# Will this change to a Trainium2 kernel pass its check?

The kernel runs 3 model parts in a row (jina, sd15, granite350) on the 8 cores of one Trainium2 chip. It is written with Tile and Bass and kept as a source tree under src/, which a build step joins into one file. The check builds it, runs it in the instruction-level simulator with the race detector on, and compares the outputs with a reference. The source before the change passes.

## The change

~~~diff
--- a/src/common/consts.py
+++ b/src/common/consts.py
@@ -9,27 +9,27 @@
     c = SimpleNamespace()
     c.eye, c.ones = r.place("eye", [128, 128]), r.place("ones", [128, 128])
     c.ramp = r.place("ramp", [128, 128], F32)
-    c.sign = r.place("sign", [128, 1], F32)
-    c.sign_row, c.own_row = r.place("sign_row", [1, 1], F32), r.place("own_row", [1, 4])
+    c.shift = r.place("shift", [128, 2], F32)
+    c.shift_row, c.own_row = r.place("shift_row", [1, 2], F32), r.place("own_row", [1, 5])
     c.eps = {e: r.place(f"eps{e}", [128, 1], F32) for e in (1e-05, 1e-06)}
     c.raw = [r.place(f"vec_raw{i}", [128, 128]) for i in range(2)]
     c.vec = [r.place(f"vec{i}", [128, 128], F32) for i in range(2)]
     return c
 def load_own(k):
     c = k.const
-    sign = k.nc.inline_tensor(np.array([[1.0], [-1.0]], np.float32), name="sign_table")
+    shift = k.nc.inline_tensor(np.array([[0.0, 1.0], [-1.0, 0.0]], np.float32), name="parity_table")
     k.stream.load("load_own", [
-        (c.sign_row, c.sign_row[:], sign[bass.ds(k.parity, 1), :]), (c.own_row, c.own_row[:, 0:3], k.ins["jina_slope"][:].unsqueeze(0)),
+        (c.shift_row, c.shift_row[:], shift[bass.ds(k.parity, 1), :]), (c.own_row, c.own_row[:, 0:3], k.ins["jina_slope"][:].unsqueeze(0)),
     ])
 def spread_own(k, bank):
     c, slope = k.const, k.jina.slope
-    with Section(k, "own", c.sign_row, c.own_row, c.ones, c.sign, slope, bank) as s:
-        d = s.dve(k.dve.tensor_copy(out=c.own_row[:, 3:4], in_=c.sign_row[:]))
+    with Section(k, "own", c.shift_row, c.own_row, c.ones, c.shift, slope, bank) as s:
+        d = s.dve(k.dve.tensor_copy(out=c.own_row[:, 3:5], in_=c.shift_row[:]))
         k.pe.wait_ge(s.DVE, d)
-        n = s.pe(k.pe.matmul(bank[:, 0:4], lhsT=c.ones[0:1, :], rhs=c.own_row[:], start=True, stop=True))
+        n = s.pe(k.pe.matmul(bank[:, 0:5], lhsT=c.ones[0:1, :], rhs=c.own_row[:], start=True, stop=True))
         k.dve.wait_ge(s.PE, n)
         s.dve(k.dve.tensor_scalar(out=slope[:], in0=bank[:, 0:3], scalar1=-1.0, scalar2=None, op0=ALU.mult))
-        s.dve(k.dve.tensor_copy(out=c.sign[:], in_=bank[:, 3:4]))
+        s.dve(k.dve.tensor_copy(out=c.shift[:], in_=bank[:, 3:5]))
 def make(k):
     c = k.const
     with Section(k, "consts", *c.eps.values()) as s:
--- a/src/jina/attend.py
+++ b/src/jina/attend.py
@@ -4,12 +4,12 @@
 from src.common.section import Section
 ACT, ALU = mybir.ActivationFunctionType, mybir.AluOpType
 def gaps(k):
-    t = k.jina
-    with Section(k, "j_gaps", t.gap, k.const.sign) as s:
+    t, shift = k.jina, k.const.shift
+    with Section(k, "j_gaps", t.gap, shift) as s:
         n = s.pool(k.pool.iota(t.gap[:], [[0, 2], [2, 640]], base=-512, channel_multiplier=-2, allow_small_or_imprecise_dtypes=True))
         k.act.wait_ge(s.POOL, n)
-        s.act(k.act.activation(out=t.gap[:, 0, :], in_=t.gap[:, 0, :], func=ACT.Abs))
-        s.act(k.act.activation(out=t.gap[:, 1, :], in_=t.gap[:, 1, :], func=ACT.Abs, bias=k.const.sign[:]))
+        for i in range(2):
+            s.act(k.act.activation(out=t.gap[:, i, :], in_=t.gap[:, i, :], func=ACT.Abs, bias=shift[:, i : i + 1]))
 def biases(k):
     t = k.jina
     with Section(k, "j_bias", t.gap, t.slope, *t.bias) as s:
--- a/src/jina/load.py
+++ b/src/jina/load.py
@@ -8,9 +8,7 @@
 def positions(k):
     t = k.jina
     x = k.ins["jina_x"][:, :].rearrange("(s p two) f -> two s p f", two=2, p=128)
-    mine, other = (x[bass.ds(at, 1)][0] for at in (k.parity, k.sp.snap(1 - k.parity)))
-    slots = [(t.x[i], t.x[i][:], (mine if i < 3 else other)[i % 3]) for i in range(6)]
-    k.stream.load("j_load_x", slots)
+    k.stream.load("j_load_x", [(t.x[i], t.x[i][:], x[i // 3, i % 3]) for i in range(6)])
 def others(k):
     t = k.jina
     k.stream.load("j_load_wqv", [_weight(k, t.wq, "q"), _weight(k, t.wv, "v")])
--- a/src/jina/qkv.py
+++ b/src/jina/qkv.py
@@ -1,4 +1,4 @@
-from concourse import mybir
+from concourse import bass, mybir
 from src.common import mm, vectors
 from src.common.section import Section
 ACT, ALU = mybir.ActivationFunctionType, mybir.AluOpType
@@ -9,10 +9,10 @@
 def keys(k):
     t = k.jina
     with Section(k, "j_keys", t.x_t, t.wk, k.ps.P0) as s:
-        s.pe(_features(k, k.ps.P0, t.wk, 0, 128, 768))
+        s.pe(_keys(k, k.ps.P0, 0, 128))
 def project(k):
     t, ps = k.jina, k.ps
-    used = (t.x_t, t.wq, t.wk, t.wv, t.k_ab, t.k_c, t.q_ab, t.q_c, t.v, k.const.vec[0], ps.P0, ps.P1, ps.b4, ps.b5, ps.b6, ps.b7)
+    used = (t.x_t, t.wq, t.wk, t.k_ab, t.k_c, t.q_ab, t.q_c, k.const.vec[0], ps.P0, ps.P1, ps.b4, ps.b5)
     with Section(k, "j_qkv", *used) as s:
         _project(k, s)
 def _turn(k, s):
@@ -31,32 +31,37 @@
         else:
             k.dve.wait_ge(s.PE, n)
             free.append((s.DVE, s.dve(k.dve.tensor_copy(out=dst, in_=src))))
-def _features(k, ps, w, lo, hi, n):
+def _keys(k, ps, lo, hi):
     t = k.jina
-    for a in range(0, n, 512):
-        b = min(n, a + 512)
-        last = mm.acc(k, ps[0 : hi - lo, a:b], ((w[:, f, lo:hi], t.x_t[:, f, a:b]) for f in range(6)))
+    for a, b in ((0, 512), (512, 768)):
+        last = mm.acc(k, ps[0 : hi - lo, a:b], ((t.wk[:, f, lo:hi], t.x_t[:, f, a:b]) for f in range(6)))
     return last
+def _queries(k, ps, lo, hi):
+    t = k.jina
+    mine = bass.ds(k.pe_parity * 384, 384)
+    return mm.acc(k, ps[0 : hi - lo, 0:384], ((t.wq[:, f, lo:hi], t.x_t[:, f, mine]) for f in range(6)))
 def _project(k, s):
     t, ps = k.jina, k.ps
     col = lambda name, i, rows: vectors.column(k, name, i, rows)
     s.dve(k.dve.tensor_scalar(out=t.k_ab[:], in0=ps.P0[:, 0:768], scalar1=col("jina_b_k", 0, 128), scalar2=None, op0=ALU.add))
-    n = s.pe(_features(k, ps.b4, t.wq, 0, 128, 384))
+    n = s.pe(_queries(k, ps.b4, 0, 128))
     k.dve.wait_ge(s.PE, n)
-    q = s.dve(k.dve.tensor_scalar(out=t.q_ab[:], in0=ps.b4[:, 0:384], scalar1=col("jina_b_q", 0, 128), scalar2=0.125, op0=ALU.add, op1=ALU.mult))
-    n = s.pe(_features(k, ps.P1, t.wk, 128, 192, 768))
+    s.dve(k.dve.tensor_scalar(out=t.q_ab[:], in0=ps.b4[:, 0:384], scalar1=col("jina_b_q", 0, 128), scalar2=0.125, op0=ALU.add, op1=ALU.mult))
+    n = s.pe(_keys(k, ps.P1, 128, 192))
     k.act.wait_ge(s.PE, n)
     s.act(k.act.activation(out=t.k_c[:], in_=ps.P1[0:64, 0:768], func=ACT.Identity, bias=col("jina_b_k", 1, 64)))
-    n = s.pe(_features(k, ps.b5, t.wq, 128, 192, 384))
+    n = s.pe(_queries(k, ps.b5, 128, 192))
     k.dve.wait_ge(s.PE, n)
     s.dve(k.dve.tensor_scalar(out=t.q_c[:], in0=ps.b5[0:64, 0:384], scalar1=col("jina_b_q", 1, 64), scalar2=0.125, op0=ALU.add, op1=ALU.mult))
-    for i, bank in enumerate((ps.b6, ps.b7, ps.b4)):
-        if bank is ps.b4:
-            k.pe.wait_ge(s.DVE, q)
-        for j in range(2):
-            block = slice(128 * (2 * i + j), 128 * (2 * i + j) + 128)
-            last = mm.acc(k, bank[:, 192 * j : 192 * j + 192], ((t.x_t[:, f, block], t.wv[:, f, :]) for f in range(6)))
-        n = s.pe(last)
-        k.act.wait_ge(s.PE, n)
-        s.act(k.act.copy(out=t.v[:, 2 * i : 2 * i + 2, :].rearrange("p a c -> p (a c)"), in_=bank[:, 0:384]))
+def values(k):
+    t, ps = k.jina, k.ps
+    banks = (ps.b6, ps.b7, ps.b5)
+    with Section(k, "j_values", t.x_t, t.wv, t.v, *banks) as s:
+        for i, bank in enumerate(banks):
+            for j in range(2):
+                block = slice(128 * (2 * i + j), 128 * (2 * i + j) + 128)
+                last = mm.acc(k, bank[:, 192 * j : 192 * j + 192], ((t.x_t[:, f, block], t.wv[:, f, :]) for f in range(6)))
+            n = s.pe(last)
+            k.act.wait_ge(s.PE, n)
+            s.act(k.act.copy(out=t.v[:, 2 * i : 2 * i + 2, :].rearrange("p a c -> p (a c)"), in_=bank[:, 0:384]))
 
--- a/src/schedule.py
+++ b/src/schedule.py
@@ -48,9 +48,10 @@
     k.dve.memset(t.wo_c[64:128], 0.0)
     for p in (t.crit, t.rest):
         k.dve.memset(p.mix[:], 0.0)
+    k.pe_parity = k.pe.snap(k.pe.partition_id() & 1)
+    j_load.positions(k)
     k.pid = k.sp.partition_id()
     k.parity = k.sp.snap(k.pid & 1)
-    j_load.positions(k)
     consts.load_own(k)
     j_load.others(k)
     vectors.load(k, name(jina.VECTORS)[:3], "act")
@@ -88,6 +89,8 @@
             j_attend.scores(k, u[n + 1], pair[(n + 1) % 2])
         if n < 9:
             j_attend.weigh(k, u[n], pair[n % 2])
+        if n == 0:
+            j_qkv.values(k)
         if 1 <= n < 10:
             j_attend.invert(k, u[n - 1])
             j_attend.turn(k, u[n - 1])
@@ -113,14 +116,13 @@
     banks = (ps.b7[:], 0), (ps.P1[:, 0:512], 0), (ps.P1[:, 512:1024], 1)
     ffn.whole(k, j_mixer.net(k, crit), (ps.P1, ps.b6, ps.b7), banks, there)
     s_load.feed(k, there)
-    g_load.past_keys(k, 1, None)
     ffn.table(k, ffn.LOGS)
     exchange.scatter(k, crit.sums[:], crit.all[:])
     s_memory.make(k)
     exchange.gather(k, k.sd15.cross[:], k.sd15.pack[:], "side")
     vectors.make(k, 1, ps.b4)
     j_mixer.total(k, crit)
-    g_load.weights(k, "q", token.drop(k))
+    g_load.past_keys(k, 1, token.drop(k))
     _norm(k, j_mixer.job(k, crit, "m"), lambda: warm(k, ps.P1, 3, 512), lambda: None)
 def _sd15(k):
     t, ps, rest, crit = k.sd15, k.ps, k.jina.rest, k.jina.crit
@@ -134,39 +136,38 @@
     exchange.gather(k, rest.all[:], rest.x1_b[:].rearrange(FLAT), "side")
     s_own.residual(k, crit.y_t)
     s_own.scores(k)
-    g_load.weights(k, "kv", token.drop(k))
+    g_load.weights(k, "q", token.drop(k))
     turn(4)()
     s_own.values(k)
     exchange.scatter(k, sums, every)
     k.drip = ffn.drip(k, j_mixer.net(k, rest))
     ffn.table(k, ffn.TANH)
-    drip(9)()
+    drip(36)()
     ffn.table(k, ffn.LOGS)
     s_cross.total(k)
-    g_load.weights(k, "o", token.drop(k))
+    g_load.weights(k, "kvo", token.drop(k))
     norm.layer(k, s_cross.job(k, "c"))
     s_cross.add_bias(k, "sd15_b_co")
     s_cross.scores(k)
-    ffn.table(k, ffn.TANH)
-    drip(3)()
+    turn(2)()
     s_cross.values(k)
-    ffn.table(k, ffn.LOGS)
     s_cross.project(k)
-    g_keys.rotation(k)
     norm.layer(k, s_cross.job(k, "m"))
+    exchange.gather(k, every, t.h[:].rearrange(FLAT))
     rows_out.turn(k, crit.y_t, crit.y, 6, 32, ps.P0)
-    exchange.gather(k, every, t.h[:].rearrange(FLAT))
     rows_out.send(k, "j_crit", crit.y, 32, 768, k.outs[0][0:256, :])
     ffn.table(k, ffn.TANH)
     s_cross.add_bias(k, "sd15_b_down")
     j_mixer.add_bias(k, rest)
-    drip(12)()
+    drip(18)()
     there = token.new(k)
     ffn.whole(k, s_feed.net(k), (ps.P1, ps.b6, ps.b7), ((ps.b7[:], 0), (ps.P1[:, 0:512], 0), (ps.P1[:, 512:1024], 1)), there)
     g_load.past_values(k, 0, 3, there)
     exchange.scatter(k, sums, every)
-    drip(12)()
-    ffn.table(k, ffn.LOGS)
+    exchange.scatter(k, rest.sums[:], rest.all[:], "side")
+    ffn.table(k, ffn.LOGS)
+    g_keys.rotation(k)
+    _keys(k, 4, (ps.P0, 0), (ps.b4, 0), (ps.b5, 0))
     s_feed.total(k)
     g_load.past_values(k, 3, 4, token.drop(k))
     g_load.weights(k, ("gate", "up", "down"), None)
@@ -174,33 +175,27 @@
     t, ps, rest, crit = k.granite, k.ps, k.jina.rest, k.jina.crit
     every, sums = t.all[:, :, 0:128], t.sums[:, :, 0:128]
     g_project.start(k, k.sd15.y_t)
-    _keys(k, 2, (ps.P0, 0), (ps.b7, 0))
     norm.rms(k, g_project.job(k, "a"))
-    _keys(k, 2, (ps.P0, 0), (ps.b7, 0))
+    rows_out.turn(k, k.sd15.y_t, k.sd15.y, 5, 32, ps.P0)
+    rows_out.send(k, "s", k.sd15.y, 32, 640, k.outs[1][:, :])
     g_project.project(k)
-    _keys(k, 2, (ps.P0, 0), (ps.b7, 0))
-    _drip(k, 3)
     g_attend.scores(k)
-    _drip(k, 6)
+    j_mixer.total(k, rest)
     g_attend.weights(k)
-    _drip(k, 9)
-    exchange.scatter(k, rest.sums[:], rest.all[:], "side")
+    norm.center(k, j_mixer.job(k, rest, "m"))
     g_attend.values(k)
-    rows_out.turn(k, k.sd15.y_t, k.sd15.y, 5, 32, ps.P0)
+    norm.finish(k, j_mixer.job(k, rest, "m"))
     g_feed.out_project(k)
     norm.rms(k, g_project.job(k, "m"))
     exchange.gather(k, every, t.h[:].rearrange(FLAT))
-    rows_out.send(k, "s", k.sd15.y, 32, 640, k.outs[1][:, :])
-    ffn.table(k, ffn.TANH)
-    j_mixer.total(k, rest)
-    norm.center(k, j_mixer.job(k, rest, "m"))
+    ffn.table(k, ffn.TANH)
+    rows_out.turn(k, rest.y_t, rest.y, 6, 64, ps.P0)
+    rows_out.send(k, "j_rest", rest.y, 64, 768, k.outs[0][256:768, :])
+    warm(k, ps.b7, 4)
     ffn.whole(k, g_feed.net(k), (ps.P1, ps.b6, ps.b7), ((ps.b6[:], 0), (ps.b7[:], 0)))
     exchange.scatter(k, sums, every)
-    ffn.table(k, ffn.LOGS)
-    norm.finish(k, j_mixer.job(k, rest, "m"))
-    rows_out.turn(k, rest.y_t, rest.y, 6, 64, ps.P0)
+    warm(k, ps.P0, 5)
     g_feed.total(k)
     rows_out.turn(k, t.y_t, t.y, 8, 16, ps.P1)
     rows_out.send(k, "g", t.y, 16, 1024, k.outs[2][:, :], parity=False, stream=None)
-    rows_out.send(k, "j_rest", rest.y, 64, 768, k.outs[0][256:768, :])
 
~~~

## Review

The diff moves j_load.positions ahead of k.parity, moves wv projections into j_qkv.values, and reorders much of src/schedule.py. Which calls surround the moved lines in the first part of src/schedule.py as it stood?

~~~text
$ cat -n src/schedule.py | sed -n '28,107p'
28	    k.jina = j_plan.place(k.arena)
29	    k.sd15 = s_plan.place(k.arena, k.jina)
30	    k.granite = g_plan.place(k.arena, k.jina)
31	    k.vec_rows = vectors.table(jina.VECTORS, sd15.VECTORS + granite.VECTORS)
32	    with tc.manual_schedule():
33	        _begin(k)
34	        _jina(k)
35	        _sd15(k)
36	        _granite(k)
37	def _norm(k, job, gap, rest):
38	    norm.center(k, job)
39	    gap()
40	    norm.finish(k, job)
41	    rest()
42	def _begin(k):
43	    name = lambda layer: [n for n, _ in layer]
44	    t, ps = k.jina, k.ps
45	    j_load.keys(k)
46	    consts.make(k)
47	    k.dve.memset(k.sd15.wcq[:, :, 640:688], 0.0)
48	    k.dve.memset(t.wo_c[64:128], 0.0)
49	    for p in (t.crit, t.rest):
50	        k.dve.memset(p.mix[:], 0.0)
51	    k.pid = k.sp.partition_id()
52	    k.parity = k.sp.snap(k.pid & 1)
53	    j_load.positions(k)
54	    consts.load_own(k)
55	    j_load.others(k)
56	    vectors.load(k, name(jina.VECTORS)[:3], "act")
57	    ffn.table(k, ffn.LOGS)
58	    warm(k, ps.b7, 10)
59	    vectors.load(k, name(jina.VECTORS)[3:], "sp")
60	    j_qkv.turn(k)
61	    j_qkv.keys(k)
62	    consts.spread_own(k, ps.b6)
63	    j_attend.gaps(k)
64	    vectors.make(k, 0, ps.b7)
65	    j_load.own(k)
66	    s_load.memory(k)
67	    s_load.own(k, None)
68	    vectors.load(k, name(sd15.VECTORS + granite.VECTORS), "sp")
69	    g_keys.shift_table(k)
70	    s_load.cross(k, None)
71	    j_qkv.project(k)
72	    j_attend.biases(k)
73	    j_mixer.own_rows(k)
74	    g_load.past_keys(k, 0, None)
75	def _keys(k, n, *banks):
76	    for i in range(n):
77	        k.keys.send(banks[i % len(banks)])
78	def _drip(k, n):
79	    for _ in range(n):
80	        next(k.drip, None)
81	def _attention(k):
82	    crit, rest = k.jina.crit, k.jina.rest
83	    u = j_attend.units(crit, 0) + j_attend.units(rest, 3)
84	    pair = (k.ps.P0, k.ps.P1)
85	    j_attend.scores(k, u[0], pair[0])
86	    for n in range(11):
87	        if n < 8:
88	            j_attend.scores(k, u[n + 1], pair[(n + 1) % 2])
89	        if n < 9:
90	            j_attend.weigh(k, u[n], pair[n % 2])
91	        if 1 <= n < 10:
92	            j_attend.invert(k, u[n - 1])
93	            j_attend.turn(k, u[n - 1])
94	        if n >= 2:
95	            j_attend.mix(k, u[n - 2])
96	        if n == 4:
97	            exchange.scatter(k, crit.mix_in[:], crit.mix[:])
98	def _jina(k):
99	    t, ps = k.jina, k.ps
100	    crit, rest = t.crit, t.rest
101	    k.keys = g_keys.drip(k)
102	    next(k.keys)
103	    _attention(k)
104	    j_mixer.project(k, crit)
105	    _norm(k, j_mixer.job(k, crit, "a"), lambda: warm(k, ps.P1, 3, 512), lambda: warm(k, ps.P1, 2, 512))
106	    exchange.gather(k, crit.all[:], crit.x1_b[:].rearrange(FLAT))
107	    exchange.scatter(k, rest.mix_in[:], rest.mix[:], "side")
~~~

Lines 71 to 74 place j_qkv.project before g_load.past_keys(k, 0, None), while the diff puts values inside _attention, after that load; line 53 had positions behind parity. Hazard one: a granite load may now share bytes with live jina tiles. Where does src/jina/plan.py place x_t, wv, gap and the other tiles?

~~~text
$ cat -n src/jina/plan.py | sed -n '1,70p'
1	from types import SimpleNamespace
2	from src.common.arena import F32
3	from src.jina.config import CRIT, D, HIDDEN, REST, TILES
4	def place(arena):
5	    t = SimpleNamespace(crit=SimpleNamespace(part=CRIT), rest=SimpleNamespace(part=REST))
6	    _attention(t, arena.region("jina_attn"))
7	    w = arena.region("jina_weights")
8	    t.wo_ab, t.wo_c = (w.place(f"j_wo_{x}", [128, 4, D]) for x in ("ab", "c"))
9	    t.w_gate, t.w_up = (w.place(f"j_w_{x}", [128, TILES, HIDDEN]) for x in ("gate", "up"))
10	    t.w_down = w.place("j_w_down", [128, HIDDEN // 128, D])
11	    r = arena.region("jina_rows")
12	    for p in (t.crit, t.rest):
13	        _rows(p, r)
14	        _feed(p, r)
15	    t.xo = r.place("j_xo", [96, D])
16	    t.xo_t = r.place("j_xo_t", [128, TILES, 96], F32)
17	    t.y_s = r.place("s_y", [32, 640])
18	    return t
19	def _attention(t, r):
20	    t.x = [r.place(f"j_x{i}", [128, D]) for i in range(6)]
21	    t.x_t = r.place("j_x_t", [128, TILES, D])
22	    t.wq, t.wk, t.wv = (r.place(f"j_w{x}", [128, TILES, 192]) for x in "qkv")
23	    at = r.used
24	    t.gap = r.place("j_gap", [128, 2, 640], F32)
25	    after, r.used = r.used, at
26	    third = r.place("j_s2", [128, D], F32), r.place("j_p2", [128, D])
27	    r.used = after
28	    t.slope = r.place("j_slope", [128, 3], F32)
29	    t.bias = [r.place(f"j_bias{c}", [128, 2, 640], F32) for c in range(3)]
30	    t.k_ab, t.k_c = r.place("j_k_ab", [128, D]), r.place("j_k_c", [64, D])
31	    t.q_ab, t.q_c = r.place("j_q_ab", [128, 384]), r.place("j_q_c", [64, 384])
32	    t.v = r.place("j_v", [128, 6, 192])
33	    t.s = [*(r.place(f"j_s{i}", [128, D], F32) for i in range(2)), third[0]]
34	    t.p = [*(r.place(f"j_p{i}", [128, D]) for i in range(2)), third[1]]
35	    t.pt = [r.place(f"j_pt{i}", [128, D]) for i in range(2)]
36	    t.diag = [r.place(f"j_diag{i}", [128, 128]) for i in range(2)]
37	    t.low, t.sum, t.inv = ([r.place(f"j_{x}{i}", [128, 1], F32) for i in range(3)] for x in ("low", "sum", "inv"))
38	def _rows(p, r):
39	    n, rows = p.part.name, p.part.rows
40	    p.mix = r.place(f"j_mix_{n}", [128, 8, rows])
41	    p.mix_in = r.place(f"j_mix_in_{n}", [128, 8, rows])
42	    p.x1 = r.place(f"j_x1_{n}", [128, TILES, rows], F32)
43	    p.x1_b = r.place(f"j_x1_b_{n}", [128, TILES, rows])
44	    p.all = r.place(f"j_all_{n}", [128, 8, TILES * rows])
45	    p.sums = r.place(f"j_sums_{n}", [128, 8, TILES * rows])
46	    p.y_t = r.place(f"j_y_t_{n}", [128, TILES, rows])
47	    p.y = r.place(f"j_y_{n}", [rows, D])
48	    p.z, p.c, p.w = (r.place(f"j_{x}_{n}", [128, TILES, rows], F32) for x in "zcw")
49	    p.z_b, p.q = (r.place(f"j_{x}_{n}", [128, TILES, rows]) for x in ("z_b", "q"))
50	    p.r = r.place(f"j_r_{n}", [128, 2, rows], F32)
51	def _feed(p, r):
52	    n, rows = p.part.name, p.part.count
53	    p.scratch = r.used
54	    p.big = [[r.place(f"j_f{i}{j}_{n}", [128, rows], F32) for i in range(3)] for j in range(2 if rows == 256 else 1)]
55	    p.hid = [r.place(f"j_hid{m}_{n}", [128, rows]) for m in range(3)]
~~~

The listing of src/jina/plan.py stacks x, x_t, wq, wk, wv and gap in the region jina_attn; where that region starts is not shown yet. Line 30 of src/schedule.py places the granite tiles from k.arena and k.jina with g_plan.place. At which offsets do the granite tiles lie, and do they reuse bytes of jina tiles?

~~~text
$ cat -n src/granite/plan.py | sed -n '1,60p'
1	from types import SimpleNamespace
2	from src.common.arena import F32
3	from src.granite.config import B, D, HEADS, KV, PAIRS, TILES
4	def place(arena, jina):
5	    t = SimpleNamespace(all=jina.crit.all, sums=jina.crit.sums, big=jina.crit.big, hid=jina.crit.hid)
6	    t.wq = arena.region("granite_wq").place("g_wq", [128, TILES, D])
7	    w = arena.region("granite_wkv")
8	    t.wk, t.wv = (w.place(f"g_w{x}", [128, TILES, 256]) for x in "kv")
9	    f = arena.region("granite_feed")
10	    t.w_gate, t.w_up = (f.place(f"g_w_{x}", [128, TILES, 256]) for x in ("gate", "up"))
11	    t.w_down = f.place("g_w_down", [128, 2, D])
12	    past, keys, values = (arena.region(f"granite_{x}") for x in ("past", "keys", "values"))
13	    cut = lambda r, x: [r.place(f"g_{x}{i}", [128, PAIRS // 4, 128]) for i in range(4)]
14	    t.past = cut(past, "past")
15	    t.keys = cut(keys, "keys")
16	    t.values = cut(values, "values")
17	    t.wo = arena.region("granite_wo").place("g_wo", [128, TILES, D])
18	    r = arena.region("granite_rotation")
19	    t.rot, t.shift = r.place("g_rot", [128, 128]), r.place("g_shift", [128, 128], F32)
20	    t.q2 = r.place("g_q2", [128, 2, B, HEADS])
21	    _rows(t, arena.region("granite_rows"))
22	    return t
23	def _rows(t, r):
24	    t.x, t.w = (r.place(f"g_{x}", [128, TILES, B], F32) for x in "xw")
25	    t.q, t.h, t.mix, t.y_t = (r.place(f"g_{x}", [128, TILES, B]) for x in ("q", "h", "mix", "y_t"))
26	    t.r = r.place("g_r", [128, 2, B], F32)
27	    t.qkv = r.place("g_qkv", [128, 12, B])
28	    t.k_new, t.v_new = (r.place(f"g_{x}_new", [64, B, KV], F32) for x in "kv")
29	    t.prod = r.place("g_prod", [64, B * HEADS])
30	    t.st, t.pt = r.place("g_st", [128, 512]), r.place("g_pt", [128, 2, B, HEADS])
31	    t.diag = [r.place(f"g_diag{i}", [128, 128]) for i in range(2)]
32	    t.low, t.high = r.place("g_low", [128, 2], F32), r.place("g_high", [128, 2])
33	    t.p_new, t.inv, t.add, t.odd = (r.place(f"g_{x}", [64, B * HEADS], F32) for x in ("p_new", "inv", "add", "odd"))
34	    t.y = r.place("g_y", [B, D])
~~~

Lines 28 to 30 of src/schedule.py pass k.arena to the plans, and context lines of the diff import from src.common. Does src/common/arena.py tie tiles that share bytes to one another, or leave the order to the caller?

~~~text
$ cat -n src/common/arena.py | sed -n '1,60p'
1	from types import SimpleNamespace
2	from concourse import mybir
3	F32, BF16 = mybir.dt.float32, mybir.dt.bfloat16
4	SIZE = 212768
5	BANK = 512
6	KB = 1024
7	MAP = {
8	    "const": (0, 6),
9	    "jina_weights": (6, 27),
10	    "granite_feed": (6, 12),
11	    "tokens": (33, 0.25),
12	    "jina_rows": (33.25, 59.75),
13	    "jina_attn": (93, 66),
14	    "sd15_rows": (93, 6.25),
15	    "granite_past": (99.25, 16),
16	    "granite_wq": (119, 16),
17	    "granite_wo": (135, 16),
18	    "granite_wkv": (151, 8),
19	    "sd15_weights": (159, 31),
20	    "granite_values": (159, 16),
21	    "granite_rows": (176, 13),
22	    "granite_rotation": (206, 1.75),
23	    "granite_keys": (190, 16),
24	}
25	class Region:
26	    def __init__(self, arena, start, size):
27	        self.arena, self.start, self.size, self.used = arena, start, size, 0
28	    def place(self, name, shape, dtype=BF16):
29	        nbytes = 4 if dtype == F32 else 2
30	        for n in shape[1:]:
31	            nbytes *= n
32	        at = self.used
33	        self.used = -(-(at + nbytes) // 32) * 32
34	        assert self.used <= self.size, f"{name}: {self.used} bytes, the region has {self.size}"
35	        return self.arena.nc.alloc_sbuf_tensor_at(name, list(shape), dtype, offset=self.arena.base + self.start + at)
36	class Arena:
37	    def __init__(self, nc):
38	        self.nc = nc
39	        self.base = -(-nc.sbuf_base // 32) * 32
40	        nc.alloc_sbuf_tensor("arena", [128, SIZE], mybir.dt.uint8)
41	        self.ps = SimpleNamespace()
42	        for i in range(2):
43	            setattr(self.ps, f"P{i}", nc.alloc_psum_tensor(f"P{i}", [128, 2 * BANK], F32))
44	        for i in range(4, 8):
45	            setattr(self.ps, f"b{i}", nc.alloc_psum_tensor(f"b{i}", [128, BANK], F32))
46	        self.consts, self.tokens = self.region("const"), self.region("tokens")
47	    def region(self, name, skip=0):
48	        start, size = (int(n * KB) for n in MAP[name])
49	        assert start + size <= SIZE, name
50	        return Region(self, start + skip, size - skip)
~~~

By src/common/arena.py lines 13, 15 and 35 granite_past starts 6400 bytes into jina_attn (99.25 less 93 KB), and src/jina/plan.py lines 20 to 22 stack x, x_t, wq, wk and wv there; the file itself states no order between them. Which code defines past_keys, uses t.past, and fills or reads x_t and wv?

~~~text
$ grep -rnE 'past_keys|past_values|\.past\b|\.x_t\b|\bwv\b|^D\b|^D,|^PAIRS|PAIRS =|D, .*=|def (send|load|drip)\b' src
src/schedule.py:74:    g_load.past_keys(k, 0, None)
src/schedule.py:116:    g_load.past_keys(k, 1, None)
src/schedule.py:166:    g_load.past_values(k, 0, 3, there)
src/schedule.py:171:    g_load.past_values(k, 3, 4, token.drop(k))
src/common/rows_out.py:11:def send(k, name, y, rows, d, dst, parity=True, stream="side"):
src/common/stream.py:10:    def load(self, name, loads, queue="sp", after=None):
src/common/vectors.py:13:def load(k, names, queue):
src/common/ffn.py:89:def drip(k, net):
src/jina/config.py:2:D, TILES, HIDDEN, HEAD = 768, 6, 384, 64
src/jina/plan.py:21:    t.x_t = r.place("j_x_t", [128, TILES, D])
src/jina/plan.py:22:    t.wq, t.wk, t.wv = (r.place(f"j_w{x}", [128, TILES, 192]) for x in "qkv")
src/jina/load.py:5:    return w, w[:], k.ins[f"jina_w_{x}"][:, :].rearrange(TILED, p=128)
src/jina/load.py:16:    k.stream.load("j_load_wqv", [_weight(k, t.wq, "q"), _weight(k, t.wv, "v")])
src/jina/qkv.py:7:    with Section(k, "j_turn_x", *t.x, t.x_t, k.const.eye, k.ps.P0, k.ps.P1) as s:
src/jina/qkv.py:11:    with Section(k, "j_keys", t.x_t, t.wk, k.ps.P0) as s:
src/jina/qkv.py:15:    used = (t.x_t, t.wq, t.wk, t.wv, t.k_ab, t.k_c, t.q_ab, t.q_c, t.v, k.const.vec[0], ps.P0, ps.P1, ps.b4, ps.b5, ps.b6, ps.b7)
src/jina/qkv.py:27:        dst, src = t.x_t[:, :, 128 * i : 128 * i + 128], bank[:, 0:768].rearrange("p (f r) -> p f r", f=6)
src/jina/qkv.py:38:        last = mm.acc(k, ps[0 : hi - lo, a:b], ((w[:, f, lo:hi], t.x_t[:, f, a:b]) for f in range(6)))
src/jina/qkv.py:58:            last = mm.acc(k, bank[:, 192 * j : 192 * j + 192], ((t.x_t[:, f, block], t.wv[:, f, :]) for f in range(6)))
src/sd15/cross.py:19:        z=t.x[:], z_b=t.z_b[:], src=(t.x, t.z_b), bank=k.ps.b6, t=t, tiles=TILES, n=ROWS, dim=D, gain=f"sd15_g_{x}",
src/sd15/config.py:2:D, TILES, HEADS, WIDTH, ROWS, KEYS, MEM = 640, 5, 8, 80, 32, 256, 128
src/sd15/plan.py:9:    t.wq, t.wk, t.wv = (w.place(f"s_w{x}", [128, TILES, WIDTH]) for x in "qkv")
src/sd15/own.py:11:        z=rows, z_b=rows, src=(y0,), bank=k.ps.b6, t=t, tiles=TILES, n=ROWS, dim=D, gain="sd15_g_a", bias="sd15_b_a", eps=EPS,
src/sd15/own.py:22:    used = (t.all, t.wq, t.wk, t.wv, t.qk, t.v_t, t.low, t.neg, t.sum, t.inv, k.const.eye, ps.P1, ps.b6)
src/sd15/own.py:30:        n = s.pe(mm.acc(k, two[0:WIDTH, 0:KEYS], ((t.wv[:, f, :], every[:, f]) for f in range(TILES))))
src/sd15/load.py:6:    loads += [(w, w[:], ins[f"sd15_w_{x}"][:, :].rearrange(TILED, p=128)) for w, x in ((t.wck, "ck"), (t.wcv, "cv"))]
src/sd15/load.py:9:    return w, w[:], k.ins[f"sd15_w_{x}"][:, :].rearrange(TILED, p=128)
src/sd15/load.py:12:    k.stream.load("s_load_own", [*(_weight(k, w, x) for w, x in ((t.wq, "q"), (t.wk, "k"), (t.wv, "v"))), (t.wo, t.wo[:], k.ins["sd15_w_o"][:, :])], after=after)
src/sd15/load.py:20:    loads += blocks(t.w_down, t.w_down[:, 0:2, :], down[0:256, :].rearrange(TILED, p=128))
src/build.py:158:def load(name):
src/granite/config.py:2:D, TILES, B, KV, GROUP, HEADS, HEAD, PAST, PAIRS = 1024, 8, 16, 4, 4, 16, 64, 256, 64
src/granite/project.py:10:        z=t.x[:], src=(t.x,), bank=k.ps.b6, t=t, tiles=TILES, n=B, dim=D, gain=f"granite350_g_{x}", eps=EPS, outs=[(t.h[:], t.h)]
src/granite/project.py:20:    used = (t.h, t.wq, t.wk, t.wv, t.qkv, t.rot, t.q2, t.k_new, t.v_new, t.prod, ps.P1, ps.b6)
src/granite/project.py:23:            w, i = (t.wq, m) if m < 8 else (t.wk, m - 8) if m < 10 else (t.wv, m - 10)
src/granite/plan.py:8:    t.wk, t.wv = (w.place(f"g_w{x}", [128, TILES, 256]) for x in "kv")
src/granite/plan.py:14:    t.past = cut(past, "past")
src/granite/load.py:9:    return w, w[:], k.ins[f"granite350_w_{name}"][:, :].rearrange(TILED, p=128)
src/granite/load.py:10:def past_keys(k, half, after):
src/granite/load.py:11:    k.stream.load("g_load_keys", _past(k, "k", k.granite.past)[2 * half : 2 * half + 2], after=after)
src/granite/load.py:12:def past_values(k, first, last, after):
(43 lines in all)
~~~

The grep shows past_keys at src/granite/load.py lines 10 and 11: half 0 takes the first two g_past tiles, and line 74 of src/schedule.py still calls it before _attention. x_t and wv feed line 58 of src/jina/qkv.py. What does stream.load in src/common/stream.py wait for before its DMA writes?

~~~text
$ cat -n src/common/stream.py | sed -n '1,50p'
1	def blocks(tensor, dst, src, width=256):
2	    n = dst.shape[-1]
3	    cut = lambda ap, a: ap[:, a : min(n, a + width)] if len(ap.shape) == 2 else ap[:, :, a : min(n, a + width)]
4	    return [(tensor, cut(dst, a), cut(src, a)) for a in range(0, n, width)]
5	class Stream:
6	    def __init__(self, k):
7	        self.k = k
8	        self.rings = {"sp": [k.tc.alloc_semaphore(f"load_sp{i}") for i in range(10)], "act": [k.tc.alloc_semaphore(f"load_act{i}") for i in range(6)]}
9	        self.turn = {"sp": 0, "act": 0}
10	    def load(self, name, loads, queue="sp", after=None):
11	        ring, done, total, own = self.rings[queue], {}, {}, {}
12	        engine = {"sp": self.k.sp, "act": self.k.act}[queue]
13	        if after is not None:
14	            engine.keepalive_nop([engine.lower_ap(after[:])])
15	        with self.k.tc.tile_critical(name=name, done=done):
16	            for tensor, dst, src in loads:
17	                if tensor.name not in own:
18	                    own[tensor.name] = ring[self.turn[queue] % len(ring)], tensor
19	                    self.turn[queue] += 1
20	                    sem = own[tensor.name][0]
21	                    if sem in total:
22	                        engine.wait_ge(sem, total[sem])
23	                sem = own[tensor.name][0]
24	                engine.dma_start(out=dst, in_=src).then_inc(sem, 16)
25	                total[sem] = total.get(sem, 0) + 16
26	            last = {}
27	            for sem, tensor in own.values():
28	                last.setdefault(sem, []).append(tensor)
29	            for sem, tensors in last.items():
30	                done[(sem, total[sem])] = [t[:] for t in tensors]
~~~

By lines 13 to 24 of src/common/stream.py, load takes an optional after tensor and starts its DMAs in a tile_critical section with done=. The diff puts values in a Section named j_values over x_t, wv, v and three banks. How does Section in src/common/section.py order its tiles against earlier and later users, and does it see tiles that share bytes?

~~~text
$ cat -n src/common/section.py | sed -n '1,60p'
1	class Section:
2	    def __init__(self, k, name, *used):
3	        self.used, self.ended, self.done, self.total = used, [], {}, {}
4	        self.PE, self.ACT, self.DVE, self.POOL = k.sems
5	        self._body = k.tc.tile_critical(name=name, done=self.done)
6	    def __enter__(self):
7	        self._body.__enter__()
8	        return self
9	    def __exit__(self, kind, *rest):
10	        if kind is None:
11	            for sem, n in self.total.items():
12	                self.done.setdefault((sem, n), []).extend(t[:] for t in self.used)
13	        return self._body.__exit__(kind, *rest)
14	    def out(self, sem, count, *tensors):
15	        self.done.setdefault((sem, count), []).extend(t[:] for t in tensors)
16	    def _count(self, sem, inst):
17	        inst.then_inc(sem, 1)
18	        self.total[sem] = self.total.get(sem, 0) + 1
19	        return self.total[sem]
20	    def pe(self, inst):
21	        return self._count(self.PE, inst)
22	    def act(self, inst):
23	        return self._count(self.ACT, inst)
24	    def dve(self, inst):
25	        return self._count(self.DVE, inst)
26	    def pool(self, inst):
27	        return self._count(self.POOL, inst)
~~~

Lines 15 to 30 of stream.py and 5 to 13 of section.py leave outside order to tile_critical; neither compares bytes itself. The x_t bytes (from 9216) and first two past tiles (6400 to 14592) overlap. Does the library track waits by overlapping address, and does the simulator mark who owns SBUF bytes?

~~~text
$ grep -rnE 'def tile_critical|overlap|uninit|stale|owner|another tensor|alloc_sbuf_tensor_at' lib/concourse
(library or docs, not printed)
~~~

The library list named tile_critical in lib/concourse/tile_rust.pyi at line 849 and get_accessed_tiles at line 1110, but did not show whether waits follow addresses or who owns bytes in the simulator. Do the pages on Tile in docs say how fixed-offset tensors with shared bytes are ordered and how a read of replaced bytes is reported?

~~~text
$ grep -rnE 'alloc_sbuf_tensor_at|same bytes|shares? bytes|unwritten|another tensor|uninitiali[sz]ed|tile_critical.*(wait|order)|by address|aliased?\b' docs
(library or docs, not printed)
~~~

The grep pointed to docs/trainium-docs/programming-models/02-tile.md lines 154 to 163: for sections with done=, tensors that alloc_sbuf_tensor_at put on shared bytes under different names count as aliases. What do lines 116 to 175 nearby say of a section that reads an alias after another tensor overwrote it?

~~~text
$ cat -n docs/trainium-docs/programming-models/02-tile.md | sed -n '116,175p'
(library or docs, not printed)
~~~

For sections with done=, as here, line 153 of the Tile page says a body instruction waits for earlier work on its tensors, and line 154 has Tile order accesses to aliases (tensors that alloc_sbuf_tensor_at put on shared bytes under different names) where no body is open and where one begins or ends, so values would follow the past load. A second hazard: the diff moves key sends, six removed and six added. Which lines in src/granite/keys.py generate, wait and read past tiles?

~~~text
$ grep -rnE . src/granite/keys.py
1:import numpy as np
2:from concourse import mybir
3:from src.common import mm, vectors
4:from src.common.section import Section
5:ALU = mybir.AluOpType
6:def drip(k):
7:    t, eye = k.granite, k.const.eye
8:    bank, at = yield
9:    for i in range(16):
10:        past, keys, first = t.past[i // 4], t.keys[i // 4], 4 * (i % 4)
11:        with Section(k, "g_keys", past, keys, eye, bank) as s:
12:            for j in range(4):
13:                last = mm.turn(k, bank[:, at + 128 * j : at + 128 * j + 128], past[:, first + j, :], eye[:])
14:            n = s.pe(last)
15:            dst, src = keys[:, first : first + 4, :].rearrange("p i c -> p (i c)"), bank[:, at : at + 512]
16:            if i % 2:
17:                k.act.wait_ge(s.PE, n)
18:                s.act(k.act.copy(out=dst, in_=src))
19:            else:
20:                k.dve.wait_ge(s.PE, n)
21:                s.dve(k.dve.tensor_copy(out=dst, in_=src))
22:        bank, at = yield
23:def shift_table(k):
24:    shift = np.zeros((128, 128), np.float32)
25:    for e in range(128):
26:        shift[e, e + 32 if e % 64 < 32 else e - 32] = 1.0 if e % 64 < 32 else -1.0
27:    table = k.nc.inline_tensor(shift, name="shift_table")
28:    k.stream.load("g_load_shift", [(k.granite.shift, k.granite.shift[:], table[:, :])])
29:def rotation(k):
30:    t, c = k.granite, k.const
31:    cos, sin = (vectors.column(k, f"granite350_{x}") for x in ("cos", "sin"))
32:    with Section(k, "g_rotation", t.rot, t.shift, t.q2, c.eye, c.vec[1]) as s:
33:        d = s.dve(k.dve.tensor_scalar(out=t.shift[:], in0=t.shift[:], scalar1=sin, scalar2=None, op0=ALU.mult))
34:        k.dve.wait_ge(s.DVE, d)
35:        s.dve(k.dve.scalar_tensor_tensor(out=t.rot[:], in0=c.eye[:], scalar=cos, in1=t.shift[:], op0=ALU.mult, op1=ALU.add))
36:        s.dve(k.dve.memset(t.q2[:], 0.0))
~~~

src/granite/keys.py lines 9 to 22 turn sixteen past pieces, one per send, in traced sections; not all the other sends of src/schedule.py are printed so far, so their sum stays open. Hazard one decides first if its read is reported. How do the docs say the simulator treats an SBUF read through a tensor whose bytes another one overwrote?

~~~text
$ grep -rnE '[Ss]imulator.{0,80}(reports|raises|stops|catches|tracks).{0,100}(read|overwr|bytes)|overwritten by|last wrote|never written|not written|other tensor|different tensor' docs/trainium-docs
(library or docs, not printed)
~~~

The docs grep names a simulator report at the read (02-tile.md line 64, on tiles placed with offset=: a loop body writes a value, carries it into the next iteration and also writes another tile on the same bytes, which the compile can let pass); for straight code with fixed-offset tensors a like report is a guess, though likely. What does the check on the changed kernel report for x_t in values?

## Verdict

1. The change takes the value matmuls out of j_qkv.project (src/schedule.py line 71) and puts them in j_qkv.values, at n == 0 of _attention. g_load.past_keys(k, 0, None), at line 74 before the change, stays in _begin, now ahead of them.
2. Bytes: src/common/arena.py starts granite_past at 99.25 KB and jina_attn at 93 KB, so 6400 bytes in. By src/jina/plan.py lines 20 to 22, x takes 6 * 768 * 2 = 9216 bytes and x_t lies at 9216 to 18432. By src/granite/plan.py lines 13 and 14 each past tile takes 16 * 128 * 2 = 4096 bytes; half 0 (src/granite/load.py line 11) fills 6400 to 14592. It overwrites x_t from 9216 to 14592. wv, at 23040 to 25344, is outside granite_past.
3. Before, all readers of x_t in src/jina/qkv.py were traced ahead of the load. With done=, a body instruction waits for earlier work on its tensors, and accesses to tensors that alloc_sbuf_tensor_at put on shared bytes under different names are ordered where no body is open and where one begins or ends (02-tile.md lines 153 and 154), so the load waited for them.
4. Now the same rule makes values wait for the load, and part of x_t then holds past keys. That order excludes a race there, and no cycle was seen.
5. Open: the sum of key sends against the sixteen pieces of src/granite/keys.py, the PSUM banks of values, the moved weight loads, the PE parity slice.
6. The risk that weighs most is step 4: likely reported as a read of bytes that are now another tensor's.

Forecast: bad read.

## The check

~~~text
tile_stack_jina_sd15_granite350.py: 36 modules, 1509 lines
E   concourse.bass_interp.WorkerFailure: Worker process crashed during simulation: 1 (exit code 1), 2 (exit code 1), 3 (exit code 1), 4 (exit code 1), 5 (exit code 1), 6 (exit code 1), 7 (exit code 1), 8 (exit code 1)
E   Worker 1 raised RuntimeError: Attempt to read data for sbuf tensor timed_kernel/j_x_t_112 (id: 25) accessed memory that's potentially conflicting with
E     - timed_kernel/g_past0_239 (debug: Some(OpDebugInfo(OpDebugInfoData { op_name: None, tensorizer_id: None, filename: Some("tile_stack_jina_sd15_granite350.py"), lineno: Some(38), bass_funcname: Some("common_arena__Region.place"), kernel_name: Some("test_tile_stack_jina_sd15_granite350:timed_kernel"), 
E    [len(self.mem_ids) = 195]
E   caused by RuntimeError: in instruction I-622: OpDebugInfo(OpDebugInfoData { op_name: None, tensorizer_id: None, filename: Some("tile_stack_jina_sd15_granite350.py"), lineno: Some(197), bass_funcname: Some("common_mm__acc"), kernel_name: Some("test_tile_stack_jina_sd15_granite350:timed_kernel"), 
E   (The other workers' errors are in this exception's `raised`, and on stderr.)
1 failed
~~~

## Finding the cause

The output shows that a j_x_t read in mm.acc met bytes last written through g_past0, so the past load, line 74 of src/schedule.py before the change, precedes values in effect. Where do k.keys sends and the calls after _attention stand against the first g_past load in the changed schedule?

~~~text
$ cat -n src/schedule.py | sed -n '66,145p'
66	    j_load.own(k)
67	    s_load.memory(k)
68	    s_load.own(k, None)
69	    vectors.load(k, name(sd15.VECTORS + granite.VECTORS), "sp")
70	    g_keys.shift_table(k)
71	    s_load.cross(k, None)
72	    j_qkv.project(k)
73	    j_attend.biases(k)
74	    j_mixer.own_rows(k)
75	    g_load.past_keys(k, 0, None)
76	def _keys(k, n, *banks):
77	    for i in range(n):
78	        k.keys.send(banks[i % len(banks)])
79	def _drip(k, n):
80	    for _ in range(n):
81	        next(k.drip, None)
82	def _attention(k):
83	    crit, rest = k.jina.crit, k.jina.rest
84	    u = j_attend.units(crit, 0) + j_attend.units(rest, 3)
85	    pair = (k.ps.P0, k.ps.P1)
86	    j_attend.scores(k, u[0], pair[0])
87	    for n in range(11):
88	        if n < 8:
89	            j_attend.scores(k, u[n + 1], pair[(n + 1) % 2])
90	        if n < 9:
91	            j_attend.weigh(k, u[n], pair[n % 2])
92	        if n == 0:
93	            j_qkv.values(k)
94	        if 1 <= n < 10:
95	            j_attend.invert(k, u[n - 1])
96	            j_attend.turn(k, u[n - 1])
97	        if n >= 2:
98	            j_attend.mix(k, u[n - 2])
99	        if n == 4:
100	            exchange.scatter(k, crit.mix_in[:], crit.mix[:])
101	def _jina(k):
102	    t, ps = k.jina, k.ps
103	    crit, rest = t.crit, t.rest
104	    k.keys = g_keys.drip(k)
105	    next(k.keys)
106	    _attention(k)
107	    j_mixer.project(k, crit)
108	    _norm(k, j_mixer.job(k, crit, "a"), lambda: warm(k, ps.P1, 3, 512), lambda: warm(k, ps.P1, 2, 512))
109	    exchange.gather(k, crit.all[:], crit.x1_b[:].rearrange(FLAT))
110	    exchange.scatter(k, rest.mix_in[:], rest.mix[:], "side")
111	    ffn.table(k, ffn.TANH)
112	    j_mixer.add_bias(k, crit)
113	    _keys(k, 6, (ps.P0, 0), (ps.b4, 0), (ps.b5, 0))
114	    warm(k, ps.P0, 3)
115	    there = token.new(k)
116	    banks = (ps.b7[:], 0), (ps.P1[:, 0:512], 0), (ps.P1[:, 512:1024], 1)
117	    ffn.whole(k, j_mixer.net(k, crit), (ps.P1, ps.b6, ps.b7), banks, there)
118	    s_load.feed(k, there)
119	    ffn.table(k, ffn.LOGS)
120	    exchange.scatter(k, crit.sums[:], crit.all[:])
121	    s_memory.make(k)
122	    exchange.gather(k, k.sd15.cross[:], k.sd15.pack[:], "side")
123	    vectors.make(k, 1, ps.b4)
124	    j_mixer.total(k, crit)
125	    g_load.past_keys(k, 1, token.drop(k))
126	    _norm(k, j_mixer.job(k, crit, "m"), lambda: warm(k, ps.P1, 3, 512), lambda: None)
127	def _sd15(k):
128	    t, ps, rest, crit = k.sd15, k.ps, k.jina.rest, k.jina.crit
129	    every, sums = t.all[:, :, 0:160], t.sums[:, :, 0:160]
130	    turn = lambda n: lambda: _keys(k, n, (ps.P0, 0), (ps.b4, 0), (ps.b5, 0))
131	    drip = lambda n: lambda: _drip(k, n)
132	    _norm(k, s_own.first_job(k, crit.y_t), lambda: warm(k, ps.P1, 3, 512), lambda: None)
133	    exchange.gather(k, every, t.h[:].rearrange(FLAT))
134	    j_mixer.project(k, rest)
135	    norm.layer(k, j_mixer.job(k, rest, "a"))
136	    exchange.gather(k, rest.all[:], rest.x1_b[:].rearrange(FLAT), "side")
137	    s_own.residual(k, crit.y_t)
138	    s_own.scores(k)
139	    g_load.weights(k, "q", token.drop(k))
140	    turn(4)()
141	    s_own.values(k)
142	    exchange.scatter(k, sums, every)
143	    k.drip = ffn.drip(k, j_mixer.net(k, rest))
144	    ffn.table(k, ffn.TANH)
145	    drip(36)()
~~~

Line 75 loads the first half of g_past, line 93 of src/schedule.py reads x_t afterwards, and line 113 shows the first sends after _attention; those counted at lines 113 and 140 are six and four. The load could follow values. Which file and line call past_keys or send?

~~~text
$ grep -rnE 'potentially conflicting|uninitialized|Deadlock|Race|past_keys|_keys\(k, [0-9n]|keys\.send' src
src/schedule.py:75:    g_load.past_keys(k, 0, None)
src/schedule.py:76:def _keys(k, n, *banks):
src/schedule.py:78:        k.keys.send(banks[i % len(banks)])
src/schedule.py:113:    _keys(k, 6, (ps.P0, 0), (ps.b4, 0), (ps.b5, 0))
src/schedule.py:125:    g_load.past_keys(k, 1, token.drop(k))
src/schedule.py:130:    turn = lambda n: lambda: _keys(k, n, (ps.P0, 0), (ps.b4, 0), (ps.b5, 0))
src/schedule.py:170:    _keys(k, 4, (ps.P0, 0), (ps.b4, 0), (ps.b5, 0))
src/granite/load.py:10:def past_keys(k, half, after):
~~~

The grep shows past_keys called at lines 75 and 125 of src/schedule.py, and send at line 78. The rest of src/schedule.py now holds norm.center and norm.finish on either side of g_attend.values. What is the order of the sends from line 145 on?

~~~text
$ cat -n src/schedule.py | sed -n '145,202p'
145	    drip(36)()
146	    ffn.table(k, ffn.LOGS)
147	    s_cross.total(k)
148	    g_load.weights(k, "kvo", token.drop(k))
149	    norm.layer(k, s_cross.job(k, "c"))
150	    s_cross.add_bias(k, "sd15_b_co")
151	    s_cross.scores(k)
152	    turn(2)()
153	    s_cross.values(k)
154	    s_cross.project(k)
155	    norm.layer(k, s_cross.job(k, "m"))
156	    exchange.gather(k, every, t.h[:].rearrange(FLAT))
157	    rows_out.turn(k, crit.y_t, crit.y, 6, 32, ps.P0)
158	    rows_out.send(k, "j_crit", crit.y, 32, 768, k.outs[0][0:256, :])
159	    ffn.table(k, ffn.TANH)
160	    s_cross.add_bias(k, "sd15_b_down")
161	    j_mixer.add_bias(k, rest)
162	    drip(18)()
163	    there = token.new(k)
164	    ffn.whole(k, s_feed.net(k), (ps.P1, ps.b6, ps.b7), ((ps.b7[:], 0), (ps.P1[:, 0:512], 0), (ps.P1[:, 512:1024], 1)), there)
165	    g_load.past_values(k, 0, 3, there)
166	    exchange.scatter(k, sums, every)
167	    exchange.scatter(k, rest.sums[:], rest.all[:], "side")
168	    ffn.table(k, ffn.LOGS)
169	    g_keys.rotation(k)
170	    _keys(k, 4, (ps.P0, 0), (ps.b4, 0), (ps.b5, 0))
171	    s_feed.total(k)
172	    g_load.past_values(k, 3, 4, token.drop(k))
173	    g_load.weights(k, ("gate", "up", "down"), None)
174	def _granite(k):
175	    t, ps, rest, crit = k.granite, k.ps, k.jina.rest, k.jina.crit
176	    every, sums = t.all[:, :, 0:128], t.sums[:, :, 0:128]
177	    g_project.start(k, k.sd15.y_t)
178	    norm.rms(k, g_project.job(k, "a"))
179	    rows_out.turn(k, k.sd15.y_t, k.sd15.y, 5, 32, ps.P0)
180	    rows_out.send(k, "s", k.sd15.y, 32, 640, k.outs[1][:, :])
181	    g_project.project(k)
182	    g_attend.scores(k)
183	    j_mixer.total(k, rest)
184	    g_attend.weights(k)
185	    norm.center(k, j_mixer.job(k, rest, "m"))
186	    g_attend.values(k)
187	    norm.finish(k, j_mixer.job(k, rest, "m"))
188	    g_feed.out_project(k)
189	    norm.rms(k, g_project.job(k, "m"))
190	    exchange.gather(k, every, t.h[:].rearrange(FLAT))
191	    ffn.table(k, ffn.TANH)
192	    rows_out.turn(k, rest.y_t, rest.y, 6, 64, ps.P0)
193	    rows_out.send(k, "j_rest", rest.y, 64, 768, k.outs[0][256:768, :])
194	    warm(k, ps.b7, 4)
195	    ffn.whole(k, g_feed.net(k), (ps.P1, ps.b6, ps.b7), ((ps.b6[:], 0), (ps.b7[:], 0)))
196	    exchange.scatter(k, sums, every)
197	    warm(k, ps.P0, 5)
198	    g_feed.total(k)
199	    rows_out.turn(k, t.y_t, t.y, 8, 16, ps.P1)
200	    rows_out.send(k, "g", t.y, 16, 1024, k.outs[2][:, :], parity=False, stream=None)
~~~

From line 145 on, keys are sent at lines 152 and 170. The diff defines values in src/jina/qkv.py over x_t, wv, v, b6, b7 and b5. What does its section as it now stands use that the past load would meet?

~~~text
$ cat -n src/jina/qkv.py | sed -n '1,70p'
1	from concourse import bass, mybir
2	from src.common import mm, vectors
3	from src.common.section import Section
4	ACT, ALU = mybir.ActivationFunctionType, mybir.AluOpType
5	def turn(k):
6	    t = k.jina
7	    with Section(k, "j_turn_x", *t.x, t.x_t, k.const.eye, k.ps.P0, k.ps.P1) as s:
8	        _turn(k, s)
9	def keys(k):
10	    t = k.jina
11	    with Section(k, "j_keys", t.x_t, t.wk, k.ps.P0) as s:
12	        s.pe(_keys(k, k.ps.P0, 0, 128))
13	def project(k):
14	    t, ps = k.jina, k.ps
15	    used = (t.x_t, t.wq, t.wk, t.k_ab, t.k_c, t.q_ab, t.q_c, k.const.vec[0], ps.P0, ps.P1, ps.b4, ps.b5)
16	    with Section(k, "j_qkv", *used) as s:
17	        _project(k, s)
18	def _turn(k, s):
19	    t, free = k.jina, []
20	    for i in range(6):
21	        bank = (k.ps.P0, k.ps.P1)[i % 2]
22	        if i >= 2:
23	            k.pe.wait_ge(*free[i - 2])
24	        for f in range(6):
25	            last = mm.turn(k, bank[:, 128 * f : 128 * f + 128], t.x[i][:, 128 * f : 128 * f + 128], k.const.eye[:])
26	        n = s.pe(last)
27	        dst, src = t.x_t[:, :, 128 * i : 128 * i + 128], bank[:, 0:768].rearrange("p (f r) -> p f r", f=6)
28	        if i % 2:
29	            k.act.wait_ge(s.PE, n)
30	            free.append((s.ACT, s.act(k.act.copy(out=dst, in_=src))))
31	        else:
32	            k.dve.wait_ge(s.PE, n)
33	            free.append((s.DVE, s.dve(k.dve.tensor_copy(out=dst, in_=src))))
34	def _keys(k, ps, lo, hi):
35	    t = k.jina
36	    for a, b in ((0, 512), (512, 768)):
37	        last = mm.acc(k, ps[0 : hi - lo, a:b], ((t.wk[:, f, lo:hi], t.x_t[:, f, a:b]) for f in range(6)))
38	    return last
39	def _queries(k, ps, lo, hi):
40	    t = k.jina
41	    mine = bass.ds(k.pe_parity * 384, 384)
42	    return mm.acc(k, ps[0 : hi - lo, 0:384], ((t.wq[:, f, lo:hi], t.x_t[:, f, mine]) for f in range(6)))
43	def _project(k, s):
44	    t, ps = k.jina, k.ps
45	    col = lambda name, i, rows: vectors.column(k, name, i, rows)
46	    s.dve(k.dve.tensor_scalar(out=t.k_ab[:], in0=ps.P0[:, 0:768], scalar1=col("jina_b_k", 0, 128), scalar2=None, op0=ALU.add))
47	    n = s.pe(_queries(k, ps.b4, 0, 128))
48	    k.dve.wait_ge(s.PE, n)
49	    s.dve(k.dve.tensor_scalar(out=t.q_ab[:], in0=ps.b4[:, 0:384], scalar1=col("jina_b_q", 0, 128), scalar2=0.125, op0=ALU.add, op1=ALU.mult))
50	    n = s.pe(_keys(k, ps.P1, 128, 192))
51	    k.act.wait_ge(s.PE, n)
52	    s.act(k.act.activation(out=t.k_c[:], in_=ps.P1[0:64, 0:768], func=ACT.Identity, bias=col("jina_b_k", 1, 64)))
53	    n = s.pe(_queries(k, ps.b5, 128, 192))
54	    k.dve.wait_ge(s.PE, n)
55	    s.dve(k.dve.tensor_scalar(out=t.q_c[:], in0=ps.b5[0:64, 0:384], scalar1=col("jina_b_q", 1, 64), scalar2=0.125, op0=ALU.add, op1=ALU.mult))
56	def values(k):
57	    t, ps = k.jina, k.ps
58	    banks = (ps.b6, ps.b7, ps.b5)
59	    with Section(k, "j_values", t.x_t, t.wv, t.v, *banks) as s:
60	        for i, bank in enumerate(banks):
61	            for j in range(2):
62	                block = slice(128 * (2 * i + j), 128 * (2 * i + j) + 128)
63	                last = mm.acc(k, bank[:, 192 * j : 192 * j + 192], ((t.x_t[:, f, block], t.wv[:, f, :]) for f in range(6)))
64	            n = s.pe(last)
65	            k.act.wait_ge(s.PE, n)
66	            s.act(k.act.copy(out=t.v[:, 2 * i : 2 * i + 2, :].rearrange("p a c -> p (a c)"), in_=bank[:, 0:384]))
~~~

The last results show that values in src/jina/qkv.py lines 56 to 66 uses x_t and wv last, and that schedule.py lines 113, 140, 152 and 170 send six, four, two and four: sixteen pieces, with the first at line 113. Does the check pass once the first half of g_past loads behind values?

The message names a read of j_x_t, in mm.acc, of bytes last written through g_past0. src/schedule.py line 75 loads half 0 of g_past, whose tiles lie at 6400 to 14592 bytes of jina_attn, over x_t from 9216 to 14592. Before the change, the value matmuls stood in j_qkv.project, ahead of that load. The change moved them to j_qkv.values, called at line 93, and left the load where it was. Both sections pass done=, and Tile orders accesses to these aliases at the edges of the bodies, so values waits for the earlier load and then reads past keys through x_t (src/jina/qkv.py line 63). The cure places the load directly behind values. The first send, at line 113, still follows it.

~~~diff
--- a/src/schedule.py
+++ b/src/schedule.py
@@ -72,7 +72,6 @@
     j_qkv.project(k)
     j_attend.biases(k)
     j_mixer.own_rows(k)
-    g_load.past_keys(k, 0, None)
 def _keys(k, n, *banks):
     for i in range(n):
         k.keys.send(banks[i % len(banks)])
@@ -91,6 +90,7 @@
             j_attend.weigh(k, u[n], pair[n % 2])
         if n == 0:
             j_qkv.values(k)
+            g_load.past_keys(k, 0, None)
         if 1 <= n < 10:
             j_attend.invert(k, u[n - 1])
             j_attend.turn(k, u[n - 1])
~~~

The conflict between j_x_t and g_past0 should be gone, since the load is traced behind the last read of x_t and waits for it. The check likely passes; the moved norm and output calls of the change were not fully examined and remain the risk.

~~~text
tile_stack_jina_sd15_granite350.py: 36 modules, 1509 lines
Relative error of output 0 in the simulator: 3.979e-03
Relative error of output 1 in the simulator: 7.116e-03
Relative error of output 2 in the simulator: 7.388e-03
1 passed
~~~

The fix was run again with one part left out at a time (lines of the changed kernel):
- src/schedule.py:75: needed; without it: E   concourse.bass_interp.WorkerFailure: Worker process crashed during simulation: 1 (exit code 1), 2 (exit code 1), 3 (exit code 1), 4 (exit code 1), 5 (exit code 1), 6 (exit code 1), 7 (exit code 1)
- src/schedule.py:94: needed; without it: E   concourse.bass_interp.WorkerFailure: Worker process crashed during simulation: 1 (exit code 1), 2 (exit code 1), 3 (exit code 1), 4 (exit code 1), 5 (exit code 1), 6 (exit code 1), 7 (exit code 1)

## Why

The change moved the value matmuls from j_qkv.project to j_qkv.values, called inside _attention, but left g_load.past_keys(k, 0, None) in _begin, ahead of them. In src/common/arena.py, granite_past starts 6400 bytes into jina_attn; g_past0 and g_past1 fill bytes 6400 to 14592 there, while x_t lies at 9216 to 18432. The load therefore overwrote part of x_t before values read it. The run of the changed kernel stopped at a j_x_t read, in mm.acc, that conflicted with g_past0. With only that load moved directly behind j_qkv.values, the check passed; with the early load kept as well, the run crashed, though its printed line gives no cause.

In these runs, the kernel failed with the first past-key load traced ahead of the value matmuls' reads of x_t, and passed with it traced behind them.

Read before the verdict: src/schedule.py:28-107, src/jina/plan.py:1-70, src/granite/plan.py:1-60, src/common/arena.py:1-60, src/common/stream.py:1-50, src/common/section.py:1-60, docs/trainium-docs/programming-models/02-tile.md:116-175.
